# Will this change to a Trainium2 kernel pass its check?

The kernel runs 4 model parts in a row (deberta, fastc, griffin, zamba) on the 8 cores of one Trainium2 chip. It is written with Tile and Bass and kept as a source tree under src/, which a build step joins into one file. The check builds it, runs it in the instruction-level simulator with the race detector on, and compares the outputs with a reference. The source before the change passes.

## The change

~~~diff
--- /dev/null
+++ b/src/common/sems.py
@@ -0,0 +1,7 @@
+COUNTS = {"pe": 6, "act": 5, "dve": 7, "pool": 4}
+class Sems:
+    def __init__(self, nc, tc):
+        print("free sems", len(nc.free_semaphores))
+        for engine, count in COUNTS.items():
+            setattr(self, engine, [tc.alloc_semaphore(f"{engine}{i}") for i in range(count)])
+
--- a/src/deberta/attend.py
+++ b/src/deberta/attend.py
@@ -1,49 +1,122 @@
-import concourse.bass as bass
 from concourse import mybir
 from src.common.arena import BF16, F32, P, WORK
 from src.common.consts import HALF0
 from src.deberta.config import E, T
 ACT, ALU, AXIS = mybir.ActivationFunctionType, mybir.AluOpType, mybir.AxisListType
+TILES, GROUPS = 9, 3
 def run(g):
     nc, d, arena = g.nc, g.deberta, g.arena
     put = lambda name, shape, dtype=BF16: arena.place(WORK, "de_" + name, shape, dtype)
     d.p, d.diag = put("p", [P, 2, T]), put("diag", [P, 2, P])
     d.pt = put("pt", [P, 2, 6, 384])
-    d.stat = put("stat", [P, 9, 4], F32)
+    d.stat = put("stat", [P, TILES, 4], F32)
     d.mixt = put("mixt", [P, 776])
+    d.bv = put("bv", [P, 2], F32)
     nc.gpsimd.memset(d.mixt[:], 0.0)
-    for n in range(9):
-        head, i = (0, n) if n < 6 else (1, n - 6)
-        lanes = slice(head * E, head * E + E)
-        q = (d.qb if head else d.qt)[lanes, i * P : (i + 1) * P]
-        s = arena.pair(n % 2, 384)
-        far = d.far_b[:, 256 - P * i :] if head else d.far_a[:, 640 - P * i :]
-        for j in range(2):
-            nc.tensor.matmul(s[:, j, :], lhsT=q, rhs=d.kt[lanes, j * 384 : (j + 1) * 384], start=True, stop=False)
-            nc.tensor.matmul(s[:, j, :], lhsT=g.c.anti[:], rhs=far[:, j * 384 : (j + 1) * 384], start=False, stop=True)
-        top, total, inv = (d.stat[:, n, k : k + 1] for k in range(3))
-        nc.vector.tensor_reduce(top, s, AXIS.XY, ALU.max, negate=True)
-        p = d.p[:, n % 2, :]
-        nc.scalar.activation(p.rearrange("p (b n) -> p b n", b=2), s, ACT.Exp, bias=top, accum_out=total)
-        nc.vector.reciprocal(inv, total)
-        diag = d.diag[:, n % 2, :]
-        nc.vector.tensor_scalar(diag, g.c.eye[:], inv, None, ALU.mult)
-        turned = arena.pair(2, 384)
-        for r in range(6):
-            nc.tensor.matmul(turned[:, r // 3, (r % 3) * P : (r % 3 + 1) * P], lhsT=p[:, r * P : (r + 1) * P], rhs=diag, start=True, stop=True)
-        group, at = n // 3 % 2, n % 3
-        out = d.pt[:, group, :, at * P : (at + 1) * P]
-        nc.vector.tensor_copy(out[:, 0:3, :], turned[:, 0, :].rearrange("p (r t) -> p r t", r=3))
-        nc.scalar.copy(out[:, 3:6, :], turned[:, 1, :].rearrange("p (r t) -> p r t", r=3))
-        if at == 2:
-            mix = arena.bank(6 + n // 3 % 2)[lanes, 0:384]
-            for r in range(6):
-                nc.tensor.matmul(mix, lhsT=d.v[:, r, lanes], rhs=d.pt[:, group, r, :], start=r == 0, stop=r == 5)
-            bias = d.cols[lanes, 2:3]
-            if head == 0:
-                first = 4 + 384 * (n // 3)
-                nc.vector.tensor_scalar(d.mixt[lanes, first : first + 384], mix, bias, None, ALU.add)
-            else:
-                for h in range(2):
-                    nc.vector.tensor_scalar(d.mixt[lanes, 4 + 384 * h : 388 + 384 * h], mix, bias, g.c.table[lanes, HALF0 + h : HALF0 + h + 1], ALU.add, ALU.mult)
+    nc.vector.tensor_scalar(d.bv[:], g.c.table[:, HALF0 : HALF0 + 2], d.cols[:, 2:3], None, ALU.mult)
+    scored, turned, mixed = g.sem.pe[:3]
+    raised, moved, stored_a = g.sem.act[:3]
+    peaked, inverted, scaled, kept, stored_b = g.sem.dve[:5]
+    done = {
+        (scored, TILES): [d.qt[:], d.qb[:], d.kt[:], d.far_a[:], d.far_b[:], g.c.anti[:]],
+        (raised, TILES): [arena.pairs[0][:], arena.pairs[1][:]],
+        (moved, TILES): [arena.pairs[2][:]],
+        (kept, TILES): [arena.pairs[2][:]],
+        (scaled, TILES): [d.stat[:], g.c.eye[:]],
+        (turned, 2 * TILES): [d.p[:], d.diag[:]],
+        (mixed, GROUPS): [d.v[:], d.pt[:]],
+        (stored_a, 3): [d.mixt[:], arena.pairs[3][:], d.cols[:], d.bv[:], g.c.table[:]],
+        (stored_b, 1): [d.mixt[:], arena.pairs[3][:], d.bv[:], g.c.table[:]],
+        (peaked, TILES): [],
+        (inverted, TILES): [],
+    }
+    with g.tc.tile_critical(name="de_attend", done=done):
+        for s in range(TILES + 3):
+            if s < TILES:
+                score(g, s, scored, raised)
+                top(g, s, scored, peaked)
+                lift(g, s, peaked, turned, raised)
+            if 2 <= s < TILES + 2:
+                keep(g, s - 2, turned, mixed, kept, moved)
+            if 1 <= s < TILES + 1:
+                scale(g, s - 1, raised, turned, inverted, scaled)
+                turn(g, s - 1, scaled, kept, moved, turned)
+            if s >= 5 and s % 3 == 2 or s == TILES + 2:
+                mix(g, (s - 5) // 3 if s < TILES + 2 else GROUPS - 1, kept, moved, mixed, stored_a)
+                store(g, (s - 5) // 3 if s < TILES + 2 else GROUPS - 1, mixed, stored_a, stored_b)
+def lanes_of(n):
+    return slice(E, 2 * E) if n >= 6 else slice(0, E)
+def score(g, n, scored, raised):
+    pe, d, lanes = g.nc.tensor, g.deberta, lanes_of(n)
+    i = n % 6
+    q, far = ((d.qb, d.far_b[:, 256 - P * i :]) if n >= 6 else (d.qt, d.far_a[:, 640 - P * i :]))
+    s = g.arena.pair(n % 2, 384)
+    if n >= 2:
+        pe.wait_ge(raised, n - 1)
+    for j in range(2):
+        cols = slice(j * 384, j * 384 + 384)
+        pe.matmul(s[:, j, :], lhsT=g.c.anti[:], rhs=far[:, cols], start=True, stop=False)
+        last = pe.matmul(s[:, j, :], lhsT=q[lanes, i * P : (i + 1) * P], rhs=d.kt[lanes, cols], start=False, stop=True)
+    last.then_inc(scored, 1)
+def top(g, n, scored, peaked):
+    dve = g.nc.vector
+    dve.wait_ge(scored, n + 1)
+    dve.tensor_reduce(g.deberta.stat[:, n, 0:1], g.arena.pair(n % 2, 384), AXIS.XY, ALU.max, negate=True).then_inc(peaked, 1)
+def lift(g, n, peaked, turned, raised):
+    act, d = g.nc.scalar, g.deberta
+    act.wait_ge(peaked, n + 1)
+    if n >= 2:
+        act.wait_ge(turned, 2 * (n - 1))
+    p = d.p[:, n % 2, :].rearrange("p (b n) -> p b n", b=2)
+    act.activation(p, g.arena.pair(n % 2, 384), ACT.Exp, bias=d.stat[:, n, 0:1], accum_out=d.stat[:, n, 1:2]).then_inc(raised, 1)
+def scale(g, n, raised, turned, inverted, scaled):
+    dve, d = g.nc.vector, g.deberta
+    dve.wait_ge(raised, n + 1)
+    dve.reciprocal(d.stat[:, n, 2:3], d.stat[:, n, 1:2]).then_inc(inverted, 1)
+    dve.wait_ge(inverted, n + 1)
+    if n >= 2:
+        dve.wait_ge(turned, 2 * (n - 1))
+    dve.tensor_scalar(d.diag[:, n % 2, :], g.c.eye[:], d.stat[:, n, 2:3], None, ALU.mult).then_inc(scaled, 1)
+def turn(g, n, scaled, kept, moved, turned):
+    pe, d = g.nc.tensor, g.deberta
+    pe.wait_ge(scaled, n + 1)
+    for bank, blocks, free in ((4, range(0, 4), moved), (5, range(4, 6), kept)):
+        if n >= 1:
+            pe.wait_ge(free, n)
+        for r in blocks:
+            out = g.arena.bank(bank)[:, (r - blocks[0]) * P : (r - blocks[0] + 1) * P]
+            last = pe.matmul(out, lhsT=d.p[:, n % 2, r * P : (r + 1) * P], rhs=d.diag[:, n % 2, :], start=True, stop=True)
+        last.then_inc(turned, 1)
+def keep(g, n, turned, mixed, kept, moved):
+    d, group, at = g.deberta, n // 3, n % 3 * P
+    out = d.pt[:, group % 2, :, at : at + P]
+    cut = lambda bank, r: g.arena.bank(bank)[:, 0 : r * P].rearrange("p (r t) -> p r t", r=r)
+    for engine, copy, value, to, src, sem in ((g.nc.scalar, g.nc.scalar.copy, 2 * n + 1, out[:, 0:4, :], cut(4, 4), moved),
+                                              (g.nc.vector, g.nc.vector.tensor_copy, 2 * n + 2, out[:, 4:6, :], cut(5, 2), kept)):
+        engine.wait_ge(turned, value)
+        if group >= 2 and at == 0:
+            engine.wait_ge(mixed, group - 1)
+        copy(to, src).then_inc(sem, 1)
+def mix(g, m, kept, moved, mixed, stored_a):
+    pe, d, lanes = g.nc.tensor, g.deberta, lanes_of(3 * m)
+    pe.wait_ge(kept, 3 * m + 3)
+    pe.wait_ge(moved, 3 * m + 3)
+    if m == 2:
+        pe.wait_ge(stored_a, 1)
+    for r in range(6):
+        last = pe.matmul(g.arena.bank(6 + m % 2)[lanes, 0:384], lhsT=d.v[:, r, lanes], rhs=d.pt[:, m % 2, r, :], start=r == 0, stop=r == 5)
+    last.then_inc(mixed, 1)
+def store(g, m, mixed, stored_a, stored_b):
+    act, dve, d, lanes = g.nc.scalar, g.nc.vector, g.deberta, lanes_of(3 * m)
+    mixed_m = g.arena.bank(6 + m % 2)[lanes, 0:384]
+    act.wait_ge(mixed, m + 1)
+    if m < 2:
+        act.activation(d.mixt[lanes, 4 + 384 * m : 388 + 384 * m], mixed_m, ACT.Identity, bias=d.cols[lanes, 2:3]).then_inc(stored_a, 1)
+        return
+    half = lambda h: (d.mixt[lanes, 4 + 384 * h : 388 + 384 * h], g.c.table[lanes, HALF0 + h : HALF0 + h + 1], d.bv[lanes, h : h + 1])
+    out, mask, bias = half(0)
+    act.activation(out, mixed_m, ACT.Identity, scale=mask, bias=bias).then_inc(stored_a, 1)
+    out, mask, bias = half(1)
+    dve.wait_ge(mixed, m + 1)
+    dve.tensor_scalar(out, mixed_m, mask, bias, ALU.mult, ALU.add).then_inc(stored_b, 1)
 
--- a/src/main.py
+++ b/src/main.py
@@ -3,6 +3,7 @@
 from src.common.arena import Arena
 from src.common.consts import Consts
 from src.common.exchange import Exchange
+from src.common.sems import Sems
 from src.common.stream import Stream
 from src.deberta import config as deberta
 from src.griffin import config as griffin
@@ -19,6 +20,7 @@
     nc = tc.nc
     arena = Arena(nc)
     g = SimpleNamespace(nc=nc, tc=tc, ins=ins, outs=outs, arena=arena)
+    g.sem = Sems(nc, tc)
     g.c = Consts(nc, arena)
     g.stream = Stream(nc, arena)
     g.exchange = Exchange(nc, tc)
~~~

## Review

The change rewrites src/deberta/attend.py as a tile_critical section with manual semaphores and adds src/common/sems.py. This look asks how the arena places tiles, which PSUM banks pair and bank return, and whether arena.pairs exists as a list with four entries.

~~~text
$ cat -n src/common/arena.py | sed -n '1,33p'
1	from concourse import bass, mybir
2	BF16 = mybir.dt.bfloat16
3	F32 = mybir.dt.float32
4	SIZE = {BF16: 2, F32: 4}
5	P = 128
6	CONSTS = (16512, 16512 + 8192)
7	WEIGHTS = (CONSTS[1], CONSTS[1] + 9 * 12288)
8	WORK = (WEIGHTS[1], 229344)
9	class Arena:
10	    def __init__(self, nc):
11	        self.nc, self.at, self.first = nc, {}, {}
12	        self.slab = nc.alloc_sbuf_tensor("slab", [P, (WORK[1] - CONSTS[0]) // 4], F32)
13	        self.pairs = [nc.alloc_psum_tensor(f"pair{i}", [P, 1024], F32) for i in range(4)]
14	    def place(self, region, name, shape, dtype=BF16):
15	        at = self.at.setdefault(region, region[0])
16	        size = SIZE[dtype]
17	        for n in shape[1:]:
18	            size *= n
19	        self.at[region] = at + -(-size // 32) * 32
20	        self.first[name] = at
21	        assert self.at[region] <= region[1], f"{name}: region ends at {region[1]}, needs {self.at[region]}"
22	        return self.nc.alloc_sbuf_tensor_at(name, list(shape), dtype, offset=at)
23	    def over(self, old, name, shape, dtype=BF16):
24	        return self.nc.alloc_sbuf_tensor_at(name, list(shape), dtype, offset=self.first[old])
25	    def restart(self, region, at=None):
26	        self.at[region] = region[0] if at is None else at
27	    def bank(self, i, dtype=F32):
28	        ap = self.pairs[i // 2][:, (i % 2) * 512 : (i % 2 + 1) * 512]
29	        return ap if dtype == F32 else ap.bitcast(dtype)
30	    def pair(self, i, width):
31	        return self.pairs[i][:].rearrange("p (b n) -> p b n", b=2)[:, :, 0:width]
32	def recut(view, steps):
33	    return bass.AP(view.tensor, view.offset, steps)
~~~

Lines 13 and 27 to 31 of src/common/arena.py show four PSUM pairs of 1024 F32 columns, and bank i is half of pair i // 2, so banks 4 and 5 form pairs[2] and banks 6 and 7 form pairs[3]. This look asks what docs/ says about tile_critical, manual semaphores and the meaning of done, so that the guard before and after the section can be judged.

~~~text
$ grep -rnE 'tile_critical|alloc_semaphore|done=' docs
(library or docs, not printed)
~~~

The grep in docs looks for tile_critical, alloc_semaphore and done=. This look asks whether other lines of src/ use semaphores, critical sections or waits that could share the counts of the new section.

~~~text
$ grep -rnE 'sem|wait_ge|then_inc|critical' src
src/common/exchange.py:10:        with self.tc.collective(replica_groups=GROUP, shared_outs=[out], sems=1) as cc:
src/common/exchange.py:11:            inc = cc.remote_dma_broadcast_einops(out, src, remote_sem=cc.sems[0], **pattern)
src/common/exchange.py:12:            cc.wait_inc(cc.sems[0], inc, acquire=[out])
~~~

The grep in src shows that only src/common/exchange.py lines 10 to 12 touch semaphores, through a collective of its own. The docs grep pointed to lines 118 to 173 of docs/trainium-docs/programming-models/02-tile.md for sections with done. This look asks what Tile waits for at entry, and which obligations a section with done has.

~~~text
$ cat -n docs/trainium-docs/programming-models/02-tile.md | sed -n '116,176p'
(library or docs, not printed)
~~~

Lines 147 to 175 of 02-tile.md say that, with done, Tile holds each instruction of the body back until what came earlier on the tensors it accesses is over, adds a listed semaphore's count at entry to the waits of the body, and refuses at the build any listed non-tile memory whose bytes a pool or a non-alias tensor also holds. Hazards so far: refusal through the slab, too few free semaphores, and reuse of pairs 0 to 3 and of p, diag, pt. The arena lines show that tiles are placed at fixed offsets without pools. This look asks how docs/ treat alloc_sbuf_tensor_at over alloc_sbuf_tensor, which decides whether listing a tile over the slab is refused.

~~~text
$ grep -rnE 'alloc_sbuf_tensor_at|not its alias|semaphores? (are )?(left|free)|free_semaphores' docs
(library or docs, not printed)
~~~

This look asks what docs/ state of row tiles, PE tiles and accum_out.

~~~text
$ grep -rnE 'row tile|row-tile|row group|PE tile|accum_out' docs
(library or docs, not printed)
~~~

For two SBUF tensors of the kernel's own that share bytes and are not already aliases placed by alloc_sbuf_tensor_at, 02-tile.md line 323 names two ways: aliases within a tensor that nothing else uses and that is kept open throughout the context, or a Sync dependency of each later access on all earlier ones. The slab resembles the first. This look asks for the whole text of that rule and the rules beside it.

~~~text
$ cat -n docs/trainium-docs/programming-models/02-tile.md | sed -n '300,330p'
(library or docs, not printed)
~~~

Docs pointed to lines 187 to 189 of memories/02-psum.md for collisions of two engines on one bank. In store, ACT and DVE both read bank 6, lanes E to 2E, for m equal to 2. This look asks what lines 183 to 205 of docs/trainium-docs/memories/02-psum.md say of two reads.

~~~text
$ cat -n docs/trainium-docs/memories/02-psum.md | sed -n '183,205p'
(library or docs, not printed)
~~~

Lines 187 and 189 of 02-psum.md say that two of PE, ACT and DVE collide on hardware when they access one bank and quadrant at once, two reads by ACT and DVE included. In store for m equal to 2, act and dve both wait, of the body's semaphores, only for mixed to reach 3 and then read bank 6, lanes E to 2E. This look asks whether the simulator or race detector in lib/concourse flags such a pair.

~~~text
$ grep -rnE '[Pp][Ss][Uu][Mm].{0,40}([Cc]ollision|COLLISION|[Rr]ace|same bank)|([Cc]ollision|[Rr]ace detector|detect_races?|same bank|bank conflict).{0,60}([Pp][Ss][Uu][Mm]|bank|quadrant)' lib/concourse
(library or docs, not printed)
~~~

The lib grep pointed to line 44 of lib/concourse/race_detector.pyi. This look asks whether two reads count there too.

~~~text
$ cat -n lib/concourse/race_detector.pyi | sed -n '1,75p'
(library or docs, not printed)
~~~

Lines 45 to 46 of lib/concourse/race_detector.pyi answered the question: two engines on one PSUM bank within one quadrant, with nothing ordering them, raise PsumBankConflict, and reads count too. The ACT and DVE reads of bank 6 in store for m equal to 2 are such a pair. Open points are the slab as alias and the number of free semaphores.

## Verdict

1. The change turns the nine-tile loop of src/deberta/attend.py into one tile_critical body; Tile puts no waits of its own between the instructions inside such a body (02-tile.md, line 118), so the order across engines there rests on the body's waits.
2. p and diag: lift and scale wait for turned at 2(n-1), which turn(n-2) reaches. Score pairs: score waits for raised at n-1. Banks 4 and 5: turn waits for moved and kept at n. pt: keep waits for mixed at 1 before group 2. These hold.
3. Counts: scored, raised, moved, kept and scaled reach 9, turned 18, mixed 3, stored_a 3, stored_b 1. They match done. No other file of src/ uses wait_ge or then_inc. The step order shows no cycle of waits.
4. Heaviest risk: the last store. The old loop read mix twice on the vector engine. Now, for m equal to 2, act.activation and dve.tensor_scalar both read bank 6, lanes E to 2E. Of the body's semaphores, each waits in store only for mixed at 3; DVE never waits for stored_a, nor ACT for stored_b. race_detector.pyi lines 44 to 46 give the name PsumBankConflict to the case that two engines use one PSUM bank in one 32-partition quadrant and no order holds between them, reads too. It fires.
5. Still open: whether the slab makes the listed tiles refused, and whether enough semaphores are free. The slab resembles the first way in 02-tile.md line 323, so refusal is unlikely.

Forecast: data race.

## The check

~~~text
tile_stack_deberta_fastc_griffin_zamba.py: 34 modules, 1206 lines
E   concourse.bass_interp.WorkerRaceCondition: Worker process crashed during simulation: 1 (exit code 1), 2 (exit code 1), 3 (exit code 1), 4 (exit code 1), 5 (exit code 1), 6 (exit code 1), 7 (exit code 1), 8 (exit code 1)
E   Worker 1 raised bass_rust.PsumBankConflict: PSUM bank conflict (core 0): DVE READ(pair3) and the earlier Activation READ(pair3) both use PSUM bank 6, partitions 64-95, and nothing orders them: the earlier instruction is Activation instruction #28 and engine DVE is only synchronized with Activation instructions through #27. Two engines may not access one 2048-byte PSUM bank within the same 32-partition quadrant at the same time, reads included and whether or not their bytes overlap (here partitions 64-127 on Activation and 64-127 on DVE): the bank is one single-ported RAM per partition and the hardware does not arbitrate. On trn2 the NEFF runs to completion and NRT reports TRAINIUM_NC_ERROR_TYPE_PSUM_COLLISION (NRT_EXEC_COMPLETED_WITH_ERR, code 1004), a colliding read can return corrupted data and a colliding Activation or DVE write is mostly dropped; measured for every pairing of a PE write, an Activation read or write and a DVE read or write in one block, clean across quadrants and across banks. Order the two with a semaphore wait, or put them on different banks. (neuron-cc's sc
E   Prior Instruction I-594 : ACT Activation wait:S[DMAHW1_88]>=16 out=[dt.bfloat16@timed_kernel/de_mixt_312_set+49668:[[776, 64], [1, 384]]] in=[dt.float32@pair3_set+65536:[[1024, 64], [1, 384]], dt.float32@timed_kernel/de_bv_313_set+128:[[2, 64], [1, 1]], dt.float32@timed_kernel/table_106_set+8192:[[128, 64], [1, 1]], 0] func=ActivationFunctionType.Identity  update:S[act2]++1 layer=timed_kernel
E   Current Instruction I-596 : DVE TensorScalarPtr wait:S[Pool_88]>=4 out=[dt.bfloat16@timed_kernel/de_mixt_312_set+50052:[[776, 64], [1, 384]]] in=[dt.float32@pair3_set+65536:[[1024, 64], [1, 384]], dt.float32@timed_kernel/table_106_set+8193:[[128, 64], [1, 1]], dt.float32@timed_kernel/de_bv_313_set+129:[[2, 64], [1, 1]]] op0=AluOpType.mult reverse0=False op1=AluOpType.add reverse1=False apply_transpose=False is_tensor_scalar_addr=False is_scalar_tensor_tensor=False is_tensor_tensor_scan=False negate_second_output=False  update:S[dve4]++1 layer=timed_kernel
E   Prior READ AP: PhysicalAccessPattern(ap=[[1024, 64], [1, 384]], offset=65536, dtype=dt.float32, dynamic_ap_info=None, memref='pair3', memsetref='pair3_set', shape_register=None, bass_ap=None)
E   Current READ AP: PhysicalAccessPattern(ap=[[1024, 64], [1, 384]], offset=65536, dtype=dt.float32, dynamic_ap_info=None, memref='pair3', memsetref='pair3_set', shape_register=None, bass_ap=None)
E   Prior Instruction Traceback:
E     File "test_sim_stack_deberta_fastc_griffin_zamba.py", line 1161, in test_tile_stack_deberta_fastc_griffin_zamba
E       _rtest()
E     File "test_sim_stack_deberta_fastc_griffin_zamba.py", line 867, in test_tile_stack_deberta_fastc_griffin_zamba
E       _ret = tile_stack_deberta_fastc_griffin_zamba_kernel(tc, ins, outs)
E     File "src/main.py:27, in tile_stack_deberta_fastc_griffin_zamba_kernel
E       schedule__run(g)
E     File "src/schedule.py:9, in schedule__run
E       deberta_attend__run(g)
E     File "src/deberta/attend.py:46, in deberta_attend__run
E       deberta_attend__store(g, (s - 5) // 3 if s < deberta_attend__TILES + 2 else deberta_attend__GROUPS - 1, mixed, stored_a, stored_b)
E     File "src/deberta/attend.py:118, in deberta_attend__store
E       act.activation(out, mixed_m, deberta_attend__ACT.Identity, scale=mask, bias=bias).then_inc(stored_a, 1)
E   Current Instruction Traceback:
E     File "test_sim_stack_deberta_fastc_griffin_zamba.py", line 1161, in test_tile_stack_deberta_fastc_griffin_zamba
E       _rtest()
E     File "test_sim_stack_deberta_fastc_griffin_zamba.py", line 867, in test_tile_stack_deberta_fastc_griffin_zamba
E       _ret = tile_stack_deberta_fastc_griffin_zamba_kernel(tc, ins, outs)
E     File "src/main.py:27, in tile_stack_deberta_fastc_griffin_zamba_kernel
E       schedule__run(g)
E     File "src/schedule.py:9, in schedule__run
E       deberta_attend__run(g)
E     File "src/deberta/attend.py:46, in deberta_attend__run
E       deberta_attend__store(g, (s - 5) // 3 if s < deberta_attend__TILES + 2 else deberta_attend__GROUPS - 1, mixed, stored_a, stored_b)
E     File "src/deberta/attend.py:121, in deberta_attend__store
E       dve.tensor_scalar(out, mixed_m, mask, bias, deberta_attend__ALU.mult, deberta_attend__ALU.add).then_inc(stored_b, 1)
E   (The other workers' errors are in this exception's `raised`, and on stderr.)
1 failed
~~~

## Finding the cause

The run answered the question: the detector reports PsumBankConflict for bank 6, partitions 64 to 95, between the activation on line 118 and the tensor_scalar on line 121 of src/deberta/attend.py. The slab and the semaphore count did not stop the build. Does a wait of DVE for the third increment of stored_a remove the conflict, and does any later failure show?

The message names two reads of pair3, bank 6: the Activation read of src/deberta/attend.py line 118 and the DVE read of line 121, partitions 64 to 127 on both. In store with m equal to 2, ACT waits for mixed at 3 and DVE waits for mixed at 3. After the third mix both may start at once, since the activation increments stored_a only when it ends and DVE never waits for stored_a. Activation instruction #28 is therefore not ordered with the DVE read. The line that set it off is the tensor_scalar on line 121. stored_a gets one increment from each of the three calls of store, so its value 3 marks the end of the last ACT read, and that read itself follows mixed at 3.

~~~diff
--- a/src/deberta/attend.py
+++ b/src/deberta/attend.py
@@ -117,6 +117,6 @@
     out, mask, bias = half(0)
     act.activation(out, mixed_m, ACT.Identity, scale=mask, bias=bias).then_inc(stored_a, 1)
     out, mask, bias = half(1)
-    dve.wait_ge(mixed, m + 1)
+    dve.wait_ge(stored_a, m + 1)
     dve.tensor_scalar(out, mixed_m, mask, bias, ALU.mult, ALU.add).then_inc(stored_b, 1)
 
~~~

The conflict on bank 6 should be gone, because the DVE read now starts after the last ACT read has ended. stored_a reaches 3 without any increment of DVE after that point, so no cycle of waits arises. The check will likely pass, outputs included.

~~~text
tile_stack_deberta_fastc_griffin_zamba.py: 34 modules, 1206 lines
Relative error of output 0 in the simulator: 3.128e-03
Relative error of output 1 in the simulator: 4.639e-03
Relative error of output 2 in the simulator: 7.485e-03
Relative error of output 3 in the simulator: 8.690e-03
1 passed
~~~

## Why

In store of src/deberta/attend.py, with m equal to 2, the ACT activation and the DVE tensor_scalar both read pair3, bank 6, partitions 64 to 127. In the changed source both waited for mixed at 3, and no wait in the body ordered the two reads. The first run stopped with PsumBankConflict on this pair, naming lines 118 and 121. The patch changed only the DVE wait, to stored_a at 3, which is reached with the increment of the last ACT read, and the check passed.

The last two reads of bank 6 in attend.py, which fill two column ranges of mixt, failed when ACT and DVE made one each with no order between them, and held when DVE made both, as before the change, or when DVE waited for the increment of ACT's read.

Read before the verdict: src/common/arena.py:1-33, docs/trainium-docs/programming-models/02-tile.md:116-176, docs/trainium-docs/programming-models/02-tile.md:300-330, docs/trainium-docs/memories/02-psum.md:183-205, lib/concourse/race_detector.pyi:1-75.
